# Will this change to a Trainium2 kernel pass its check?

The kernel runs 3 model parts in a row (ditxl, bertb, codegen350) on the 8 cores of one Trainium2 chip. It is written with Tile and Bass and kept as a source tree under src/, which a build step joins into one file. The check builds it, runs it in the instruction-level simulator with the race detector on, and compares the outputs with a reference. The source before the change passes.

## The change

~~~diff
--- a/src/bertb/ff.py
+++ b/src/bertb/ff.py
@@ -51,8 +51,6 @@
         dve.tensor_tensor(t.b_r[:, f, :], out, t.b_x1b[:, f, :], ALU.add).then_inc(s.bd_dve, 1)
 def ln(k):
     t, s = k.t, k.s
-    k.pe.wait_ge(s.ck_act, 6)
-    k.pe.wait_ge(s.ck_dve, 6)
     m = Norm(t.b_r[:], t.b_rb[:], t.b_c[:], t.b_sq[:], t.b_rstd[:], t.b_t[:], t.eps5[:], c.D, STATS, (s.bd_pe, s.bd_dve, s.bd_act), {"pe": 2, "dve": 1, "act": 0})
     norm(k, m, 2, t.b_y[:], t.b_cols[:, c.G_M : c.G_M + 6], t.b_cols[:, c.B_M : c.B_M + 6])
 
--- a/src/bertb/heads.py
+++ b/src/bertb/heads.py
@@ -3,7 +3,7 @@
 from src.bertb import qkv
 from src.ditxl.config import NT as N
 BASE = dict(pe=4 * N + 2, max=2 * N, row=2, exp=2 * N, pv=2, mix=4)
-def run(k):
+def run(k, before, fill):
     t, s, pe = k.t, k.s, k.pe
     a = attn.Heads(c.NT, c.E, c.AUG, c.SCALE, qkv.BANKS, (6, 7), (t.b_qT0, t.b_qT1), (t.b_kT0, t.b_kT1), t.b_vA, t.b_pT, t.b_nmax, t.b_rec, t.b_mix, BASE)
     pe.wait_ge(s.bq_act, 2)
@@ -13,6 +13,7 @@
             qkv.turn_v(k)
             pe.wait_ge(s.bq_act, 4)
         attn.s_tile(k, a, 0, i), attn.maximum(k, a, 0, i)
+    before()
     pe.wait_ge(s.up_act, 10)
-    attn.second_half(k, a)
+    attn.second_half(k, a, fill)
 
--- a/src/bertb/oproj.py
+++ b/src/bertb/oproj.py
@@ -16,7 +16,6 @@
     t, s, pe, dve = k.t, k.s, k.pe, k.dve
     ps = k.bank(TURN, dt=BF)[:, : c.KC * c.L].rearrange("p (f l) -> p f l", l=c.L)
     pe.wait_ge(s.x_bmix, exchange.RECV)
-    pe.wait_ge(s.ro_act, 2)
     for f in range(c.KC):
         last = pe.transpose(ps[:, f, :], t.b_mr[:, f, :], t.ident[: c.L, : c.L])
     last.then_inc(s.bo_pe, 1)
--- a/src/bertb/out.py
+++ b/src/bertb/out.py
@@ -12,5 +12,5 @@
     act.wait_ge(s.br_pe, 1)
     act.copy(t.b_out[:], ps).then_inc(s.br_act, 1)
     k.pool.wait_ge(s.br_act, 1)
-    exchange.to_rank0(k, lambda r: k.y1[c.L * r : c.L * (r + 1), :], t.b_out[:], s.x_y1_0)
+    exchange.to_rank0(k, lambda r: k.y1[c.L * r : c.L * (r + 1), :], t.b_out[:], s.x_y1_0, s.sent1, s.own1)
 
--- a/src/codegen350/keys.py
+++ b/src/codegen350/keys.py
@@ -8,23 +8,28 @@
 def key_t(k, b):
     v, i = tile(k, b)
     return v[:, i, :, :].rearrange("p h e -> p (h e)")
-def turn(k, g, bank):
-    s, pe, engine = k.s, k.pe, (k.act, k.dve)[g % 2]
-    first = c.GROUP * g
+ORDER = (6, 7, 8, 9, 10, 11, 0, 1, 2, 3, 4, 5)
+BANKS = (0, 6, 7)
+def turn(k, r):
+    s, pe, engine = k.s, k.pe, (k.act, k.dve)[r % 2]
+    first = c.GROUP * ORDER[r]
     v, i = tile(k, first)
     if i == 0:
         n = c.KEYS[first // c.PIECE]
         pe.wait_ge(k.ring[n % RING], 16 * (n // RING + 1))
-    if g >= 3:
-        pe.wait_ge((s.ck_act, s.ck_dve)[(g - 3) % 2], (g - 3) // 2 + 1)
-    ps = k.bank(bank, dt=BF)
+    if r >= 3:
+        pe.wait_ge((s.ck_act, s.ck_dve)[(r - 3) % 2], (r - 3) // 2 + 1)
+    ps = k.bank(BANKS[r % 3], dt=BF)
     for b in range(c.GROUP):
         last = pe.transpose(ps[:, 128 * b : 128 * b + 128], v[:, i + b, :, :].rearrange("p h e -> p (h e)"), k.t.ident[:])
     last.then_inc(s.ck_pe, 1)
-    engine.wait_ge(s.ck_pe, g + 1)
+    engine.wait_ge(s.ck_pe, r + 1)
     out, src = v[:, i : i + c.GROUP, :, :].rearrange("p b h e -> p b (h e)"), ps.rearrange("p (b n) -> p b n", n=128)
     if engine is k.act:
         engine.copy(out, src).then_inc(s.ck_act, 1)
     else:
         engine.tensor_copy(out, src).then_inc(s.ck_dve, 1)
+def turned(k, engine, n):
+    engine.wait_ge(k.s.ck_act, n // 2)
+    engine.wait_ge(k.s.ck_dve, n // 2)
 
--- a/src/codegen350/qkv.py
+++ b/src/codegen350/qkv.py
@@ -3,7 +3,6 @@
 from src.common.norm_t import Norm, affine, center, mean_pe, scaled, variance
 from src.common.stream import RING
 from src.codegen350 import config as c
-from src.codegen350.rot import ROT
 BANKS = {"q": 0, "k": 4, "v": 5, "qr": 1, "kr": 2}
 STATS = (6, 7)
 def hand_over(k):
@@ -39,8 +38,6 @@
         dve.wait_ge(s.cq_pe, i + 1)
         dve.tensor_copy(out[:], k.bank(BANKS[n])[:, : c.B]).then_inc(s.cq_dve, 1)
         pe.wait_ge(s.cq_dve, 2 + i)
-        if i == 0:
-            pe.wait_ge(s.cr_dve, ROT)
         pe.matmul(k.bank(BANKS[n + "r"])[:, : c.B], t.c_rot[:], out[:], start=True, stop=True).then_inc(s.cq_pe, 1)
     act.wait_ge(s.cq_pe, 3)
     act.copy(t.c_v[:], k.bank(BANKS["v"])[:, : c.B]).then_inc(s.cq_act, 1)
--- a/src/common/attn.py
+++ b/src/common/attn.py
@@ -82,15 +82,18 @@
     dve.reciprocal(a.rec[:], o[:, :, a.e : a.e + 1]).then_inc(s.at_mix, 1)
     dve.wait_ge(s.at_mix, a.b["mix"] + 2 * h + 1)
     dve.tensor_mul(a.mix[:, :, a.e * h : a.e * h + a.e], o[:, :, : a.e], a.rec[:].to_broadcast([128, n, a.e])).then_inc(s.at_mix, 1)
-def second_half(k, a):
-    n = a.n
+def second_half(k, a, fill=()):
+    n, fill = a.n, iter(fill)
+    more = lambda: next(fill, lambda: None)()
     row(k, a, 0)
     empty_row(k, a, 0, k.act)
     for i in range(n):
         s_tile(k, a, 1, i)
         maximum(k, a, 1, i)
+        more()
         t_tile(k, a, 0, i)
         exp(k, a, 0, i)
+        more()
         if i:
             pv(k, a, 0, i - 1)
     row(k, a, 1)
@@ -100,6 +103,7 @@
     for i in range(n):
         t_tile(k, a, 1, i)
         exp(k, a, 1, i)
+        more()
         if i:
             pv(k, a, 1, i - 1)
     pv(k, a, 1, n - 1)
--- a/src/common/exchange.py
+++ b/src/common/exchange.py
@@ -6,11 +6,11 @@
     k.pool.remote_dma_broadcast_einops(every, mine, sem, k.s.sent, repeat=pattern)
 def scatter(k, every, mine, sem, pattern, sent=None):
     k.pool.remote_dma_broadcast_einops(every, mine, sem, sent or k.s.sent, rearrange=pattern)
-def to_rank0(k, dst_of, src, sem):
+def to_rank0(k, dst_of, src, sem, sent, own):
     for arm in k.pool.switch_core_id(n=128):
         rank = arm.logical % 8
         if rank == 0:
-            k.pool.dma_start(dst_of(0), src).then_inc(k.s.own0, 16)
+            k.pool.dma_start(dst_of(0), src).then_inc(own, 16)
             continue
         here = logical_to_physical_core_id(arm.logical)
         there = logical_to_physical_core_id(arm.logical - rank)
@@ -19,13 +19,13 @@
             if mask >> bit & 1 and bin(engines).count("1") < TO0:
                 engines |= 1 << bit
         peer = CoreAddress.from_physical(there)
-        k.pool.remote_dma(dst_of(rank), src, sem, k.s.sent0, peer.pnc, peer.rid, engines)
-def wait_rank0(k, engine, sems, sends):
+        k.pool.remote_dma(dst_of(rank), src, sem, sent, peer.pnc, peer.rid, engines)
+def wait_rank0(engine, sems, sends, sent, own):
     for arm in engine.switch_core_id(n=128):
         if arm.logical % 8:
-            engine.wait_ge(k.s.sent0, sends * TO0)
+            engine.wait_ge(sent, sends * TO0)
             continue
-        engine.wait_ge(k.s.own0, 16 * sends)
+        engine.wait_ge(own, 16 * sends)
         for sem in sems:
             engine.wait_ge(sem, 7 * TO0)
 
--- a/src/common/kernel.py
+++ b/src/common/kernel.py
@@ -5,13 +5,13 @@
 BF, F32 = mybir.dt.bfloat16, mybir.dt.float32
 ALU, ACT, AX = mybir.AluOpType, mybir.ActivationFunctionType, mybir.AxisListType
 class Kernel:
-    def __init__(self, tc, ins, outs, sems, plan, slab, psum):
+    def __init__(self, tc, ins, outs, sems, plan, psum):
         nc = tc.nc
         self.tc, self.nc, self.ins, self.outs = tc, nc, ins, outs
         self.pe, self.act, self.dve, self.pool, self.sp = nc.tensor, nc.scalar, nc.vector, nc.gpsimd, nc.sync
         self.s = SimpleNamespace(**{n: tc.alloc_semaphore(n) for n in sems})
         self.t = place_all(nc, plan)
-        self.slab, self.psum = slab, psum
+        self.psum = psum
         self.ring = [getattr(self.s, n) for n in STREAM]
     def bank(self, b, n=1, dt=F32):
         v = self.psum[:, b * BANK : (b + n) * BANK]
--- a/src/common/sems.py
+++ b/src/common/sems.py
@@ -11,5 +11,5 @@
 CODEGEN350 = (
     "rows_c cr_pe cr_dve ck_pe ck_act ck_dve x_hand_c cl_pe cl_dve cl_act cq_pe cq_dve cq_act cs_pe cs_dve cs_act cf_pe cf_act cf_dve x_part x_out"
 ).split()
-NAMES = ["su_pool", "su_dve", "sent", "sent_ff", "sent0", "own0", "at_pe", "at_max", "at_row", "at_exp", "at_pv", "at_mix", *DITXL, *BERTB, *CODEGEN350, *STREAM]
+NAMES = ["su_pool", "su_dve", "end", "sent", "sent_ff", "sent0", "own0", "sent1", "own1", "at_pe", "at_max", "at_row", "at_exp", "at_pv", "at_mix", *DITXL, *BERTB, *CODEGEN350, *STREAM]
 
--- a/src/ditxl/ln1.py
+++ b/src/ditxl/ln1.py
@@ -13,20 +13,20 @@
 def turn(k, j):
     t, s, pe = k.t, k.s, k.pe
     pe.wait_ge(s.ln_nm, j + 1)
-    if j >= 3:
-        pe.wait_ge(s.ln_ev, j - 2)
-        pe.wait_ge(s.ln_evd, j - 2)
-    slot, xh = k.bank(2 * (j % 3), 2, BF), t.d_xh[:, j % 3, :].rearrange("n (p f) -> n p f", f=c.KC)
+    if j >= 2:
+        pe.wait_ge(s.ln_ev, j - 1)
+        pe.wait_ge(s.ln_evd, j - 1)
+    slot, xh = k.bank(3 * (j % 2), 3), t.d_xh[:, j % 3, :].rearrange("n (p f) -> n p f", f=c.KC)
     for f in range(c.KC):
-        at = 128 * f if f < 5 else 1024 + 128 * (f - 5)
-        last = pe.transpose(slot[:, at : at + 128], xh[:, :, f], t.ident[:])
+        last = pe.matmul(slot[:, 128 * f : 128 * f + 128], xh[:, :, f], t.ident[:], start=True, stop=True)
     last.then_inc(s.ln_tp, 1)
 def empty(k, j):
     t, s, act, dve = k.t, k.s, k.act, k.dve
-    slot = k.bank(2 * (j % 3), 2, BF)
+    slot = k.bank(3 * (j % 2), 3)[:, : 128 * c.KC].rearrange("p (f n) -> p f n", n=128)
     out = t.d_xT[:, :, 128 * j : 128 * j + 128]
     act.wait_ge(s.ln_tp, j + 1)
-    act.copy(out[:, 0:5, :], slot[:, 0:640].rearrange("p (f n) -> p f n", n=128)).then_inc(s.ln_ev, 1)
+    act.copy(out[:, 0:4, :], slot[:, 0:4, :])
+    act.copy(out[:, 8, :], slot[:, 8, :]).then_inc(s.ln_ev, 1)
     dve.wait_ge(s.ln_tp, j + 1)
-    dve.tensor_copy(out[:, 5:9, :], slot[:, 1024:1536].rearrange("p (f n) -> p f n", n=128)).then_inc(s.ln_evd, 1)
+    dve.tensor_copy(out[:, 4:8, :], slot[:, 4:8, :]).then_inc(s.ln_evd, 1)
 
--- a/src/ditxl/out.py
+++ b/src/ditxl/out.py
@@ -14,5 +14,5 @@
         act.copy(t.d_out[:, u, 128 * f0 : 128 * (f0 + n)], ps[:, : 128 * n]).then_inc(s.ro_act, 1)
     h = c.HALVES[u]
     k.pool.wait_ge(s.ro_act, 2 * u + 2)
-    exchange.to_rank0(k, lambda r: k.y0[384 * h + c.L * r : 384 * h + c.L * (r + 1), :], t.d_out[:, u, :], (s.x_y0_0, s.x_y0_1)[u])
+    exchange.to_rank0(k, lambda r: k.y0[384 * h + c.L * r : 384 * h + c.L * (r + 1), :], t.d_out[:, u, :], (s.x_y0_0, s.x_y0_1)[u], s.sent0, s.own0)
 
--- a/src/main.py
+++ b/src/main.py
@@ -1,7 +1,7 @@
 from concourse import mybir
 from src.common.kernel import Kernel
 from src.common.sems import NAMES
-from src.plan import PLAN, SLAB
+from src.plan import PLAN
 from src.schedule import program
 ALL = ("core_a", "core_b", "hbm")
 def input_shard_spec():
@@ -22,7 +22,7 @@
     return spec
 def tile_stack_ditxl_bertb_codegen350_kernel(tc, ins, outs):
     nc = tc.nc
-    with nc.sbuf_tensor("slab", [128, SLAB // 2], mybir.dt.bfloat16) as slab, nc.psum_tensor("banks", [128, 4096], mybir.dt.float32) as psum:
-        k = Kernel(tc, ins, outs, NAMES, PLAN, slab, psum)
+    with nc.psum_tensor("banks", [128, 4096], mybir.dt.float32) as psum:
+        k = Kernel(tc, ins, outs, NAMES, PLAN, psum)
         program(k)
 
--- a/src/plan.py
+++ b/src/plan.py
@@ -32,9 +32,10 @@
 K3, end = c.key(k3_at, 3, "oproj")
 PLAN = CONST + D_COLS + B_COLS + C_CONSTS + EARLY + D_FF + B_FF + C_VALUES + C_WEIGHTS + MIDDLE + B_OVER_WO + B_OVER_FF
 PLAN += C_WO + ROWS + B_ACTS + B_FIRST + C_ACTS + K0 + K1 + K2 + K3
-SLAB = END - BASE
-FREE = SLAB - end
+FREE = END - BASE - end
 assert values_end <= b_ff_at and k0_end <= MIDDLE_AT and weights_end <= k0_at and over_wo_end <= ff_at and wo_end <= ROWS_AT
 assert c_acts_end <= k2_at and acts_end <= FIRST_AT, (c_acts_end - k2_at, acts_end - FIRST_AT)
 assert FREE >= 0, FREE
+BEFORE = ("c_row", "c_cs", "c_one", "c_csc", "c_swap")
+LAST = {n for n, *_ in C_CONSTS + C_VALUES + C_WEIGHTS + C_WO + C_ACTS + K0 + K1 + K2 + K3 if n not in BEFORE} | {"ident", "ones", "eps5", "b_cols"}
 
--- a/src/schedule.py
+++ b/src/schedule.py
@@ -8,9 +8,10 @@
 from src.codegen350 import keys, rot, scores
 from src.codegen350 import load as cload
 from src.codegen350 import qkv as cqkv
+from src import stream_order as stream
+from src.plan import LAST
 from src.common import exchange, setup
 from src.ditxl import columns, down, heads, ln1, load, mod, oproj, out, own, qkv, stats, up
-from src.stream_order import stream
 BF = mybir.dt.bfloat16
 def start(k):
     k.act.preload_act_table_set("exp_and_others")
@@ -53,32 +54,41 @@
     down.total(k, 0, 1), bqkv.hand_over(k, 1)
     up.up(k, 1, 0)
     down.total(k, 0, 2)
+    up.up(k, 1, 1)
 def bertb(k):
     bqkv.fixed(k)
     boproj.residual(k)
     bqkv.products(k), bqkv.empty(k)
-    up.up(k, 1, 1), up.up(k, 1, 2)
-    bheads.run(k)
+    bheads.run(k, lambda: up.up(k, 1, 2), [lambda m=m: down.down(k, 1, m, m + 1) for m in range(9)])
     boproj.send_mix(k, 8)
+    k.pe.wait_ge(k.s.at_mix, 8)
+    for r in range(4):
+        keys.turn(k, r)
     rot.ranks(k), rot.masks(k)
-    down.down(k, 1, 0, 9)
-    out.rows(k, 0)
+    keys.turned(k, k.pe, 4)
     boproj.project(k), boproj.ln(k)
     down.residual(k, 1)
     for p in range(3):
         down.total(k, 1, p)
-    out.rows(k, 1)
+    out.rows(k, 0), out.rows(k, 1)
     ff.up(k), ff.residual(k)
-    rot.rotation(k, 0)
-    k.pe.wait_ge(k.s.cr_dve, 22)
-    for g in range(keys.GROUPS):
-        keys.turn(k, g, (0, 6, 7)[g % 3])
-    ff.down(k), ff.ln(k)
+    for r in range(4, 8):
+        keys.turn(k, r)
+    ff.down(k)
+    keys.turned(k, k.pe, 8)
+    ff.ln(k)
     cqkv.hand_over(k)
     bout.rows(k)
+    rot.rotation(k, 1)
+    k.pe.wait_ge(k.s.br_act, 1)
+    k.pe.wait_ge(k.s.bd_act, 5)
+    for r in range(8, 12):
+        keys.turn(k, r)
 def codegen350(k):
     cqkv.zero(k)
+    keys.turned(k, k.pe, 12)
     cqkv.ln(k)
+    k.pe.wait_ge(k.s.cr_dve, rot.ROT)
     cqkv.products(k)
     scores.scores(k), scores.maximum(k)
     cff.up(k)
@@ -87,21 +97,26 @@
     scores.values(k)
     cff.share(k), cff.finish(k)
 def program(k):
-    tc, nc = k.tc, k.nc
+    tc, nc, s, t = k.tc, k.nc, k.s, k.t
     k.y0, k.y1 = nc.dram_tensor("y0_rows", [768, 1152], BF), nc.dram_tensor("y1_rows", [384, 768], BF)
-    with tc.tile_critical(name="layers"):
-        stream(k)
+    def store(*pairs):
+        for arm in tc.SwitchCoreId([mybir.EngineType.SP], n=128):
+            if arm.logical % 8 == 0:
+                for out, src in pairs:
+                    nc.sync.dma_start(out, src)
+    with tc.tile_critical(name="ditxl_bertb"):
+        stream.before_codegen(k)
         start(k)
         ditxl(k)
         bertb(k)
+        exchange.wait_rank0(k.sp, [s.x_y0_0, s.x_y0_1], 2, s.sent0, s.own0)
+    store((k.outs[0][:, :], k.y0[:, :]))
+    with tc.tile_critical(name="codegen350", done={(s.end, 1): [v[:] for n, v in vars(t).items() if n in LAST] + [k.psum[:]]}):
+        stream.in_codegen(k)
         codegen350(k)
-        k.dve.wait_ge(k.s.x_out, exchange.RECV)
-        k.pool.wait_ge(k.s.sent, 17 * exchange.SENT)
-        k.pool.wait_ge(k.s.sent_ff, 6 * exchange.SENT)
-        exchange.wait_rank0(k, k.sp, [k.s.x_y0_0, k.s.x_y0_1, k.s.x_y1_0], 3)
-    for arm in tc.SwitchCoreId([mybir.EngineType.SP], n=128):
-        if arm.logical % 8 == 0:
-            nc.sync.dma_start(k.outs[0][:, :], k.y0[:, :])
-            nc.sync.dma_start(k.outs[1][:, :], k.y1[:, :])
-            nc.sync.dma_start(k.outs[2].rearrange("t (r f) -> t r f", r=8), k.t.c_y[:])
+        exchange.wait_rank0(k.sp, [s.x_y1_0], 1, s.sent1, s.own1)
+        k.pool.wait_ge(s.x_out, exchange.RECV)
+        k.pool.wait_ge(s.sent, 17 * exchange.SENT)
+        k.pool.memset(t.c_nm[:], 0.0).then_inc(s.end, 1)
+    store((k.outs[1][:, :], k.y1[:, :]), (k.outs[2].rearrange("t (r f) -> t r f", r=8), t.c_y[:]))
 
--- a/src/stream_order.py
+++ b/src/stream_order.py
@@ -2,7 +2,7 @@
 from src.codegen350 import load as g
 from src.common.exchange import RECV
 from src.ditxl import load as d
-def stream(k):
+def before_codegen(k):
     s, wait = k.s, k.sp.wait_ge
     d.first(k)
     d.second(k)
@@ -25,6 +25,8 @@
     wait(s.sent_ff, 96)
     g.qkv(k)
     g.values(k, 0), g.values(k, 1)
+def in_codegen(k):
+    s, wait = k.s, k.sp.wait_ge
     wait(s.x_hand_c, RECV)
     g.values(k, 2), g.values(k, 3)
     wait(s.bu_pe, 3)
~~~

## Review

The diff reorders PE work in src/schedule.py, splits one critical into two and drops several waits. Which calls stood in which order in src/schedule.py before the change, around the hunks of bertb?

~~~text
$ cat -n src/schedule.py | sed -n '1,80p'
1	from concourse import mybir
2	from src.bertb import ff, qkv as bqkv
3	from src.bertb import heads as bheads
4	from src.bertb import load as bload
5	from src.bertb import oproj as boproj
6	from src.bertb import out as bout
7	from src.codegen350 import ff as cff
8	from src.codegen350 import keys, rot, scores
9	from src.codegen350 import load as cload
10	from src.codegen350 import qkv as cqkv
11	from src.common import exchange, setup
12	from src.ditxl import columns, down, heads, ln1, load, mod, oproj, out, own, qkv, stats, up
13	from src.stream_order import stream
14	BF = mybir.dt.bfloat16
15	def start(k):
16	    k.act.preload_act_table_set("exp_and_others")
17	    setup.constants(k)
18	    qkv.fixed(k)
19	    load.rows(k)
20	    bload.rows(k)
21	    cload.rows(k)
22	    stats.own(k, 6)
23	    mod.silu(k, 7)
24	    k.act.preload_act_table_set("natural_log_exp_and_others")
25	    mod.first(k, 7)
26	    columns.columns(k, 4)
27	    columns.second_biases(k)
28	    stats.columns(k, 6)
29	    for j in range(7):
30	        if j < 6:
31	            ln1.scale(k, j), ln1.turn(k, j)
32	        if j:
33	            ln1.empty(k, j - 1)
34	        if j == 2:
35	            mod.first_total(k, 7)
36	    mod.apply_first(k)
37	def ditxl(k):
38	    heads.run(k)
39	    mod.second_total(k, 0)
40	    oproj.send_mix(k)
41	    own.own_rows(k, 2)
42	    bqkv.columns(k, 6)
43	    for u in range(2):
44	        oproj.project(k, u)
45	        oproj.ln2(k, u)
46	        oproj.send_h2(k, u)
47	    for p in range(3):
48	        up.up(k, 0, p)
49	    down.residual(k, 0)
50	    down.down(k, 0, 0, 7)
51	    down.total(k, 0, 0), bqkv.hand_over(k, 0)
52	    down.down(k, 0, 7, 9)
53	    down.total(k, 0, 1), bqkv.hand_over(k, 1)
54	    up.up(k, 1, 0)
55	    down.total(k, 0, 2)
56	def bertb(k):
57	    bqkv.fixed(k)
58	    boproj.residual(k)
59	    bqkv.products(k), bqkv.empty(k)
60	    up.up(k, 1, 1), up.up(k, 1, 2)
61	    bheads.run(k)
62	    boproj.send_mix(k, 8)
63	    rot.ranks(k), rot.masks(k)
64	    down.down(k, 1, 0, 9)
65	    out.rows(k, 0)
66	    boproj.project(k), boproj.ln(k)
67	    down.residual(k, 1)
68	    for p in range(3):
69	        down.total(k, 1, p)
70	    out.rows(k, 1)
71	    ff.up(k), ff.residual(k)
72	    rot.rotation(k, 0)
73	    k.pe.wait_ge(k.s.cr_dve, 22)
74	    for g in range(keys.GROUPS):
75	        keys.turn(k, g, (0, 6, 7)[g % 3])
76	    ff.down(k), ff.ln(k)
77	    cqkv.hand_over(k)
78	    bout.rows(k)
79	def codegen350(k):
80	    cqkv.zero(k)
~~~

It showed the old order: out.rows(0) at line 65 before boproj.project, all keys.turn at lines 74-75 before ff.down. After the change turns 0 to 3 run before project, and project loses its wait on ro_act. Which PSUM banks does each function in src/bertb take, and which constants name them?

~~~text
$ grep -rnE 'k\.bank\(|^[A-Z_0-9, ]*(BANK|TURN|STATS|SLOT|OUT|UP|ROT|RES)[A-Z_0-9]* *=|^[A-Z][A-Z_0-9, ]* = [({0-9]' src/bertb
src/bertb/ff.py:5:UP, DOWN, STATS = (1, 2, 3), (4, 5), (6, 7)
src/bertb/ff.py:12:        out = k.bank(UP[q])[:, : PER * c.L]
src/bertb/ff.py:40:            out = k.bank(DOWN[f // 3])[:, c.L * (f % 3) : c.L * (f % 3) + c.L]
src/bertb/ff.py:50:        out = k.bank(DOWN[g])[:, : 3 * c.L].rearrange("p (f l) -> p f l", l=c.L)
src/bertb/config.py:1:D, T, E, FF = 768, 384, 64, 3072
src/bertb/config.py:2:KC, NT, L = 6, 3, 48
src/bertb/config.py:3:AUG = 64
src/bertb/config.py:4:SCALE = 0.125
src/bertb/config.py:5:EPS = 1e-5
src/bertb/config.py:6:HC = 24
src/bertb/config.py:9:B_V, B_O, G_A, B_A, B_DOWN, G_M, B_M, B_Q, B_K = 0, 6, 12, 18, 24, 30, 36, 42, 44
src/bertb/config.py:10:C_GA, C_BA, C_UP, C_DOWN, ROWS = 46, 54, 62, 66, 74
src/bertb/config.py:11:BROWS, WQKV, WO = 20, 22, 25
src/bertb/config.py:12:WUP, WDN = (26, 27, 28, 29), (30, 31, 32, 36)
src/bertb/load.py:3:ROW_DMAS = 11
src/bertb/qkv.py:6:BANKS = (0, 4, 5)
src/bertb/qkv.py:12:    ps = k.bank(bank, dt=BF)[:, : c.ROWS]
src/bertb/qkv.py:39:            ps = k.bank(BANKS[i])[:, : c.T]
src/bertb/qkv.py:48:    ps = [k.bank(b)[:, : c.T] for b in BANKS]
src/bertb/qkv.py:64:    ps = k.bank(BANKS[2], dt=BF)[:, : c.T]
src/bertb/out.py:4:BANK = 0
src/bertb/out.py:8:    ps = k.bank(BANK, dt=BF)[: c.L, : c.D]
src/bertb/oproj.py:6:TURN, GROUP, STATS = 0, (4, 5), (6, 7)
src/bertb/oproj.py:17:    ps = k.bank(TURN, dt=BF)[:, : c.KC * c.L].rearrange("p (f l) -> p f l", l=c.L)
src/bertb/oproj.py:28:        out = k.bank(GROUP[g])[:, : 3 * c.L]
~~~

It is open what guards bank use in project once the ro_act wait is gone. Which banks, waits and increments stand in project and ln of src/bertb/oproj.py?

~~~text
$ cat -n src/bertb/oproj.py | sed -n '1,60p'
1	from src.common import exchange
2	from src.common.kernel import ALU, BF
3	from src.common.norm_t import Norm, norm
4	from src.common.stream import RING
5	from src.bertb import config as c
6	TURN, GROUP, STATS = 0, (4, 5), (6, 7)
7	def residual(k):
8	    t, s, dve = k.t, k.s, k.dve
9	    dve.wait_ge(s.rd_dve, 7)
10	    dve.wait_ge(s.bc_dve, 1)
11	    dve.tensor_tensor(t.b_xb[:], t.d_y[:, 0, : c.KC, :], t.b_cols[:, c.B_O : c.B_O + 6].unsqueeze(2).to_broadcast([128, c.KC, c.L]), ALU.add).then_inc(s.bo_dve, 1)
12	def send_mix(k, at_mix):
13	    k.pool.wait_ge(k.s.at_mix, at_mix)
14	    exchange.scatter(k, k.t.b_mr[:], k.t.b_mix[:], k.s.x_bmix, "R (S b) i f -> S (i b) R f")
15	def project(k):
16	    t, s, pe, dve = k.t, k.s, k.pe, k.dve
17	    ps = k.bank(TURN, dt=BF)[:, : c.KC * c.L].rearrange("p (f l) -> p f l", l=c.L)
18	    pe.wait_ge(s.x_bmix, exchange.RECV)
19	    pe.wait_ge(s.ro_act, 2)
20	    for f in range(c.KC):
21	        last = pe.transpose(ps[:, f, :], t.b_mr[:, f, :], t.ident[: c.L, : c.L])
22	    last.then_inc(s.bo_pe, 1)
23	    dve.wait_ge(s.bo_pe, 1)
24	    dve.tensor_tensor(t.b_mT[:], ps, t.b_cols[:, c.B_V : c.B_V + 6].unsqueeze(2).to_broadcast([128, c.KC, c.L]), ALU.add).then_inc(s.bo_dve, 1)
25	    pe.wait_ge(k.ring[c.WO % RING], 16 * (c.WO // RING + 1))
26	    pe.wait_ge(s.bo_dve, 2)
27	    for g in range(2):
28	        out = k.bank(GROUP[g])[:, : 3 * c.L]
29	        for m in range(3):
30	            f = 3 * g + m
31	            for j in range(c.KC):
32	                last = pe.matmul(out[:, c.L * m : c.L * m + c.L], t.b_wo[:, j, 128 * f : 128 * f + 128], t.b_mT[:, j, :], start=j == 0, stop=j == c.KC - 1)
33	        last.then_inc(s.bo_pe, 1)
34	        dve.wait_ge(s.bo_pe, 2 + g)
35	        f = slice(3 * g, 3 * g + 3)
36	        dve.tensor_tensor(t.b_r[:, f, :], out.rearrange("p (f l) -> p f l", l=c.L), t.b_xb[:, f, :], ALU.add).then_inc(s.bo_dve, 1)
37	def ln(k):
38	    t, s = k.t, k.s
39	    m = Norm(t.b_r[:], t.b_rb[:], t.b_c[:], t.b_sq[:], t.b_rstd[:], t.b_t[:], t.eps5[:], c.D, STATS, (s.bo_pe, s.bo_dve, s.bo_act), {"pe": 3, "dve": 2, "act": 0})
40	    norm(k, m, 2, t.b_x1[:], t.b_cols[:, c.G_A : c.G_A + 6], t.b_cols[:, c.B_A : c.B_A + 6])
~~~

project writes bank 0 in line 21 and dve reads it in line 24; banks 4 and 5 follow, ln takes 6 and 7. keys.turn in the diff also takes 0, 6, 7; turns 0 to 3 are closed by turned(4). out.rows(k, 0) now comes after: which banks does it write in src/ditxl/out.py, and after which waits?

~~~text
$ cat -n src/ditxl/out.py | sed -n '1,20p'
1	from src.common import exchange
2	from src.common.kernel import BF
3	from src.ditxl import config as c
4	BANKS = ((0, 4), (1, 2))
5	def rows(k, u):
6	    t, s, pe, act = k.t, k.s, k.pe, k.act
7	    pe.wait_ge(s.rd_dve, 10 * u + 10)
8	    for i, (b, f0, n) in enumerate(((BANKS[u][0], 0, 5), (BANKS[u][1], 5, 4))):
9	        ps = k.bank(b, dt=BF)[: c.L, :]
10	        for f in range(n):
11	            last = pe.transpose(ps[:, 128 * f : 128 * f + 128], t.d_y[:, u, f0 + f, :], t.ident[:])
12	        last.then_inc(s.ro_pe, 1)
13	        act.wait_ge(s.ro_pe, 2 * u + i + 1)
14	        act.copy(t.d_out[:, u, 128 * f0 : 128 * (f0 + n)], ps[:, : 128 * n]).then_inc(s.ro_act, 1)
15	    h = c.HALVES[u]
16	    k.pool.wait_ge(s.ro_act, 2 * u + 2)
17	    exchange.to_rank0(k, lambda r: k.y0[384 * h + c.L * r : 384 * h + c.L * (r + 1), :], t.d_out[:, u, :], (s.x_y0_0, s.x_y0_1)[u])
~~~

Hazards so far: bank reuse among turns, project, out.rows and down.down; lost waits on ck and ro_act; counts in fill. down.down now runs inside bheads.run through more() in src/common/attn.py. Which banks do the heads use, and on what waits does each step depend?

~~~text
$ cat -n src/common/attn.py | sed -n '1,80p'
1	from src.common.kernel import ACT, ALU, AX
2	class Heads:
3	    def __init__(self, n, e, aug, scale, slots, o_banks, qT, kT, vA, pT, nmax, rec, mix, base):
4	        self.n, self.e, self.aug, self.scale, self.slots, self.o_banks = n, e, aug, scale, slots, o_banks
5	        self.qT, self.kT, self.vA, self.pT, self.nmax, self.rec, self.mix = qT, kT, vA, pT, nmax, rec, mix
6	        self.b = base
7	def slot(k, a, r):
8	    return k.bank(a.slots[r % 3], 2 if a.n > 4 else 1)
9	def spans(a):
10	    return [(x, min(512, 128 * a.n - x)) for x in range(0, 128 * a.n, 512)]
11	def s_tile(k, a, h, i):
12	    s, pe, n, b = k.s, k.pe, a.n, a.b
13	    if h == 0 and i >= 3:
14	        pe.wait_ge(s.at_max, b["max"] + i - 2)
15	    elif h == 1 and i == 0:
16	        pe.wait_ge(s.at_max, b["max"] + n - 1)
17	    elif h == 1 and i == 1:
18	        pe.wait_ge(s.at_row, b["row"] + 1)
19	    elif h == 1:
20	        pe.wait_ge(s.at_exp, b["exp"] + i - 1)
21	    r = i if h == 0 else n + 1 + 2 * i
22	    ps = slot(k, a, r)
23	    for x, w in spans(a):
24	        last = pe.matmul(ps[:, x : x + w], a.qT[h][:, 128 * i : 128 * i + 128], a.kT[h][:, x : x + w], start=True, stop=True)
25	    last.then_inc(s.at_pe, 1)
26	def maximum(k, a, h, i):
27	    s, dve, n = k.s, k.dve, a.n
28	    r = i if h == 0 else n + 1 + 2 * i
29	    dve.wait_ge(s.at_pe, a.b["pe"] + r + 1)
30	    dve.reduce_max(a.nmax[:, h * n + i : h * n + i + 1], slot(k, a, r)[:, : 128 * n], axis=AX.X, negate=True).then_inc(s.at_max, 1)
31	def row(k, a, h):
32	    s, pe, n, b = k.s, k.pe, a.n, a.b
33	    r = n if h == 0 else 3 * n + 1
34	    pe.wait_ge(s.at_max, b["max"] + n * (h + 1))
35	    if h == 1:
36	        pe.wait_ge(s.at_exp, b["exp"] + n - 1)
37	    ps = slot(k, a, r)
38	    for i in range(n):
39	        last = pe.matmul(ps[a.aug : a.aug + 1, 128 * i : 128 * i + 128], a.nmax[:, h * n + i : h * n + i + 1], k.t.ident[:], start=True, stop=True)
40	    last.then_inc(s.at_pe, 1)
41	def empty_row(k, a, h, engine):
42	    n = a.n
43	    r = n if h == 0 else 3 * n + 1
44	    engine.wait_ge(k.s.at_pe, a.b["pe"] + r + 1)
45	    out, ps = a.qT[h][a.aug : a.aug + 1, :], slot(k, a, r)[a.aug : a.aug + 1, : 128 * n]
46	    (engine.copy(out, ps) if engine is k.act else engine.tensor_copy(out, ps)).then_inc(k.s.at_row, 1)
47	def t_tile(k, a, h, i):
48	    s, pe, n, b = k.s, k.pe, a.n, a.b
49	    if i == 0:
50	        pe.wait_ge(s.at_row, b["row"] + h + 1)
51	    if h == 0:
52	        pe.wait_ge(s.at_max, b["max"] + n + i)
53	    elif i == 1:
54	        pe.wait_ge(s.at_exp, b["exp"] + n)
55	    elif i >= 3:
56	        pe.wait_ge(s.at_exp, b["exp"] + n + i - 2)
57	    r = n + 2 + 2 * i if h == 0 else 3 * n + 2 + i
58	    ps = slot(k, a, r)
59	    for x, w in spans(a):
60	        last = pe.matmul(ps[:, x : x + w], a.kT[h][:, 128 * i : 128 * i + 128], a.qT[h][:, x : x + w], start=True, stop=True)
61	    last.then_inc(s.at_pe, 1)
62	def exp(k, a, h, i):
63	    s, act, n = k.s, k.act, a.n
64	    r = n + 2 + 2 * i if h == 0 else 3 * n + 2 + i
65	    act.wait_ge(s.at_pe, a.b["pe"] + r + 1)
66	    act.activation(a.pT[:, h, i, :], slot(k, a, r)[:, : 128 * n], ACT.Exp, scale=a.scale).then_inc(s.at_exp, 1)
67	def pv(k, a, h, i):
68	    s, pe, n = k.s, k.pe, a.n
69	    pe.wait_ge(s.at_exp, a.b["exp"] + h * n + i + 1)
70	    w = a.e + 1
71	    o = k.bank(a.o_banks[h])
72	    for j in range(n):
73	        last = pe.matmul(o[:, w * j : w * j + w], a.pT[:, h, i, 128 * j : 128 * j + 128], a.vA[:, i, h, :w], start=i == 0 and j == 0, stop=i == n - 1, skip_group_check=True)
74	    if i == n - 1:
75	        last.then_inc(s.at_pv, 1)
76	def finish(k, a, h):
77	    s, dve, n, w = k.s, k.dve, a.n, a.e + 1
78	    o = k.bank(a.o_banks[h])[:, : n * w].rearrange("p (j w) -> p j w", w=w)
79	    dve.wait_ge(s.at_pv, a.b["pv"] + h + 1)
80	    if h == 1:
~~~

The down.down pieces in the fill list of src/schedule.py come from src/ditxl/down.py. Which banks and semaphores do down.down, residual and total use, and how do they depend on the order of the pieces?

~~~text
$ cat -n src/ditxl/down.py | sed -n '1,70p'
1	from src.common import exchange
2	from src.common.kernel import ALU
3	from src.common.stream import RING
4	from src.ditxl import config as c
5	BANKS = ((0, 4, 5), (1, 2, 3))
6	SUM_BANKS = ((0, 4, 5), (1, 2, 3))
7	def down(k, u, first, last_chunk):
8	    t, s, pe, dve = k.t, k.s, k.pe, k.dve
9	    if first == 0:
10	        if u == 0:
11	            for i in (c.WDN, c.WDN + 1):
12	                pe.wait_ge(k.ring[i % RING], 16 * (i // RING + 1))
13	            pe.wait_ge(s.op_act, 12)
14	        else:
15	            pe.wait_ge(s.up_act, 10)
16	            dve.wait_ge(s.sent_ff, 3 * exchange.SENT)
17	    for m in range(first, last_chunk):
18	        if m >= 3:
19	            pe.wait_ge(s.dn_dve, 9 * u + m - 2)
20	        ps = k.bank(BANKS[u][m % 3])[:, :384]
21	        for j, n in enumerate(c.CHUNKS):
22	            if m == 0:
23	                pe.wait_ge(s.up_act, 5 * u + j + 1)
24	            mm = pe.matmul(ps, t.d_wdn[:n, j, 128 * m : 128 * m + 128], t.d_hid[:n, j, :], start=j == 0, stop=j == 4)
25	        mm.then_inc(s.dn_pe, 1)
26	        dve.wait_ge(s.dn_pe, 9 * u + m + 1)
27	        dve.tensor_copy(t.d_part[:, :, m, :], ps.rearrange("p (s l) -> p s l", s=8)).then_inc(s.dn_dve, 1)
28	        if m % 3 == 2:
29	            p = m // 3
30	            k.pool.wait_ge(s.dn_dve, 9 * u + m + 1)
31	            f = slice(m - 2, m + 1)
32	            exchange.scatter(k, t.d_pr[:, u, :, f, :], t.d_part[:, :, f, :], getattr(s, f"x_ff_{u}{p}"), "R p S m l -> S p R m l", s.sent_ff)
33	def residual(k, u):
34	    t, dve = k.t, k.dve
35	    dve.tensor_tensor(t.d_r[:, u], t.d_r[:, u], t.d_mbd[:].unsqueeze(2).to_broadcast([128, c.KC, c.L]), ALU.add).then_inc(k.s.rd_dve, 1)
36	def total(k, u, p):
37	    t, s, pe, dve = k.t, k.s, k.pe, k.dve
38	    ps = k.bank(SUM_BANKS[u][p])[:, : 3 * c.L]
39	    f = slice(3 * p, 3 * p + 3)
40	    pe.wait_ge(getattr(s, f"x_ff_{u}{p}"), exchange.RECV)
41	    pe.wait_ge(s.dn_dve, 9 * u + 7 + p)
42	    for r in range(8):
43	        mm = pe.matmul(ps, t.ident[:], t.d_pr[:, u, r, f, :], start=r == 0, stop=r == 7)
44	    mm.then_inc(s.rd_pe, 1)
45	    dve.wait_ge(s.rd_pe, 3 * u + p + 1)
46	    if p == 0:
47	        dve.wait_ge(s.rd_dve, 10 * u + 1)
48	    for m in range(3):
49	        j = 3 * p + m
50	        dve.scalar_tensor_tensor(t.d_y[:, u, j, :], ps[:, c.L * m : c.L * m + c.L], t.d_mod[:, 3, j : j + 1], t.d_r[:, u, j, :], ALU.mult, ALU.add).then_inc(s.rd_dve, 1)
~~~

Lines 4-14 of src/ditxl/out.py: banks 0 and 4 for u=0, 1 and 2 for u=1, emptied by act with ro_act. Nine down pieces match nine more() calls if NT is 3, and banks 1-3 miss banks 0,4,5,6,7 of the heads. Which waits in src/bertb/ff.py guard banks 1-3 and 4-5 against the late act copies?

~~~text
$ cat -n src/bertb/ff.py | sed -n '1,58p'
1	from src.common.kernel import ACT, ALU
2	from src.common.norm_t import Norm, norm
3	from src.common.stream import RING
4	from src.bertb import config as c
5	UP, DOWN, STATS = (1, 2, 3), (4, 5), (6, 7)
6	PER = c.HC // 3
7	def up(k):
8	    t, s, pe, act = k.t, k.s, k.pe, k.act
9	    pe.wait_ge(s.rows_u, 16)
10	    pe.wait_ge(s.ro_act, 4)
11	    for q in range(3):
12	        out = k.bank(UP[q])[:, : PER * c.L]
13	        for i in range(PER):
14	            m = PER * q + i
15	            if m % 6 == 0:
16	                n = c.WUP[m // 6]
17	                w = (t.b_wup0, t.b_wup1, t.b_wup2, t.b_wup3)[m // 6]
18	                pe.wait_ge(k.ring[n % RING], 16 * (n // RING + 1))
19	            o = out[:, c.L * i : c.L * i + c.L]
20	            pe.matmul(o, t.b_up[:], t.ident[: c.HC, m : m + 1].to_broadcast([c.HC, c.L]), start=True, stop=False)
21	            for j in range(c.KC):
22	                if m == 0:
23	                    pe.wait_ge(s.bo_dve, 7 + j)
24	                last = pe.matmul(o, w[:, j, 128 * (m % 6) : 128 * (m % 6) + 128], t.b_x1[:, j, :], start=False, stop=j == c.KC - 1)
25	        last.then_inc(s.bu_pe, 1)
26	        act.wait_ge(s.bu_pe, q + 1)
27	        act.activation(t.b_hid[:, PER * q : PER * q + PER, :], out.rearrange("p (m l) -> p m l", l=c.L), ACT.Gelu_apprx_tanh).then_inc(s.bu_act, 1)
28	def residual(k):
29	    t, s, dve = k.t, k.s, k.dve
30	    dve.wait_ge(s.bo_dve, 12)
31	    dve.tensor_tensor(t.b_x1b[:], t.b_x1[:], t.b_cols[:, c.B_DOWN : c.B_DOWN + 6].unsqueeze(2).to_broadcast([128, c.KC, c.L]), ALU.add).then_inc(s.bd_dve, 1)
32	def down(k):
33	    t, s, pe, dve = k.t, k.s, k.pe, k.dve
34	    for q in range(3):
35	        pe.wait_ge(s.bu_act, q + 1)
36	        for n in ((0, 1), (2,), (3,))[q]:
37	            n = c.WDN[n]
38	            pe.wait_ge(k.ring[n % RING], 16 * (n // RING + 1))
39	        for f in range(c.KC):
40	            out = k.bank(DOWN[f // 3])[:, c.L * (f % 3) : c.L * (f % 3) + c.L]
41	            for j in range(PER * q, PER * q + PER):
42	                w = (t.b_wdn0, t.b_wdn1, t.b_wdn2, t.b_wdn3)[j // 6]
43	                last = pe.matmul(out, w[:, j % 6, 128 * f : 128 * f + 128], t.b_hid[:, j, :], start=j == 0 and f % 3 == 0, stop=j == c.HC - 1, skip_group_check=True)
44	            if q == 2 and f % 3 == 2:
45	                last.then_inc(s.bd_pe, 1)
46	    dve.wait_ge(s.bd_dve, 1)
47	    for g in range(2):
48	        dve.wait_ge(s.bd_pe, g + 1)
49	        f = slice(3 * g, 3 * g + 3)
50	        out = k.bank(DOWN[g])[:, : 3 * c.L].rearrange("p (f l) -> p f l", l=c.L)
51	        dve.tensor_tensor(t.b_r[:, f, :], out, t.b_x1b[:, f, :], ALU.add).then_inc(s.bd_dve, 1)
52	def ln(k):
53	    t, s = k.t, k.s
54	    k.pe.wait_ge(s.ck_act, 6)
55	    k.pe.wait_ge(s.ck_dve, 6)
56	    m = Norm(t.b_r[:], t.b_rb[:], t.b_c[:], t.b_sq[:], t.b_rstd[:], t.b_t[:], t.eps5[:], c.D, STATS, (s.bd_pe, s.bd_dve, s.bd_act), {"pe": 2, "dve": 1, "act": 0})
57	    norm(k, m, 2, t.b_y[:], t.b_cols[:, c.G_M : c.G_M + 6], t.b_cols[:, c.B_M : c.B_M + 6])
~~~

turn takes bank 0 at r=6, ff.down takes bank 4, both last read by act copies of rows(0). Which lines anywhere wait on or raise ro_act, ro_pe, ck_act, ck_dve, cr_dve, cr_pe, br_act, bd_act, up_act or own0?

~~~text
$ grep -rnE 'ro_act|ro_pe|ck_(act|dve|pe)|cr_(dve|pe)|br_act|bd_act|up_act|own0|hbm_act|bf_act' src
src/ditxl/down.py:15:            pe.wait_ge(s.up_act, 10)
src/ditxl/down.py:23:                pe.wait_ge(s.up_act, 5 * u + j + 1)
src/ditxl/up.py:11:        pe.wait_ge(s.up_act, 5)
src/ditxl/up.py:24:        act.activation(t.d_hid[:n, m, :], k.bank(BANKS[m])[:n, :384], ACT.Gelu_apprx_tanh, bias=t.d_cols[:n, c.B_UP + m : c.B_UP + m + 1]).then_inc(s.up_act, 1)
src/ditxl/out.py:12:        last.then_inc(s.ro_pe, 1)
src/ditxl/out.py:13:        act.wait_ge(s.ro_pe, 2 * u + i + 1)
src/ditxl/out.py:14:        act.copy(t.d_out[:, u, 128 * f0 : 128 * (f0 + n)], ps[:, : 128 * n]).then_inc(s.ro_act, 1)
src/ditxl/out.py:16:    k.pool.wait_ge(s.ro_act, 2 * u + 2)
src/schedule.py:73:    k.pe.wait_ge(k.s.cr_dve, 22)
src/common/exchange.py:13:            k.pool.dma_start(dst_of(0), src).then_inc(k.s.own0, 16)
src/common/exchange.py:28:        engine.wait_ge(k.s.own0, 16 * sends)
src/common/sems.py:4:    "x_mix0 x_mix1 op_pe op_dve op_act x_h2_00 x_h2_01 x_h2_02 x_h2_10 x_h2_11 x_h2_12 up_pe up_act dn_pe dn_dve "
src/common/sems.py:6:    "ro_pe ro_act x_y0_0 x_y0_1"
src/common/sems.py:9:    "rows_b rows_u bc_pe bc_dve bf_dve x_hand0 x_hand1 bq_pe bq_act bq_dve x_bmix bo_pe bo_dve bo_act bu_pe bu_act bd_pe bd_dve bd_act br_pe br_act x_y1_0"
src/common/sems.py:12:    "rows_c cr_pe cr_dve ck_pe ck_act ck_dve x_hand_c cl_pe cl_dve cl_act cq_pe cq_dve cq_act cs_pe cs_dve cs_act cf_pe cf_act cf_dve x_part x_out"
src/common/sems.py:14:NAMES = ["su_pool", "su_dve", "sent", "sent_ff", "sent0", "own0", "at_pe", "at_max", "at_row", "at_exp", "at_pv", "at_mix", *DITXL, *BERTB, *CODEGEN350, *STREAM]
src/bertb/ff.py:10:    pe.wait_ge(s.ro_act, 4)
src/bertb/ff.py:54:    k.pe.wait_ge(s.ck_act, 6)
src/bertb/ff.py:55:    k.pe.wait_ge(s.ck_dve, 6)
src/bertb/ff.py:56:    m = Norm(t.b_r[:], t.b_rb[:], t.b_c[:], t.b_sq[:], t.b_rstd[:], t.b_t[:], t.eps5[:], c.D, STATS, (s.bd_pe, s.bd_dve, s.bd_act), {"pe": 2, "dve": 1, "act": 0})
src/bertb/heads.py:16:    pe.wait_ge(s.up_act, 10)
src/bertb/out.py:13:    act.copy(t.b_out[:], ps).then_inc(s.br_act, 1)
src/bertb/out.py:14:    k.pool.wait_ge(s.br_act, 1)
src/bertb/oproj.py:19:    pe.wait_ge(s.ro_act, 2)
src/codegen350/rot.py:7:        dve.memset(t.c_first[:], one).then_inc(s.cr_dve, 1)
src/codegen350/rot.py:8:        dve.memset(t.c_fr[:], one).then_inc(s.cr_dve, 1)
src/codegen350/rot.py:15:        dve.memset(out, value).then_inc(s.cr_dve, 1)
src/codegen350/rot.py:16:    dve.memset(t.c_hrow[:, 0, 64:128], 0.0).then_inc(s.cr_dve, 1)
src/codegen350/rot.py:17:    dve.memset(t.c_hrow[:, 1, 0:64], 0.0).then_inc(s.cr_dve, 1)
src/codegen350/rot.py:21:    dve.wait_ge(s.cr_dve, 13)
src/codegen350/rot.py:25:            dve.tensor_copy(t.c_row[:, 0, at], t.c_cs[:, 0, :]).then_inc(s.cr_dve, 1)
src/codegen350/rot.py:26:            dve.tensor_scalar(t.c_row[:, 1, at], t.c_cs[:, 1, :], -1.0 if odd else 1.0, None, ALU.mult).then_inc(s.cr_dve, 1)
src/codegen350/rot.py:27:    pe.wait_ge(s.cr_dve, 21)
src/codegen350/rot.py:31:    last.then_inc(s.cr_pe, 1)
src/codegen350/rot.py:33:    dve.wait_ge(s.cr_pe, 1)
src/codegen350/rot.py:34:    dve.tensor_copy(t.c_csc[:], ps).then_inc(s.cr_dve, 1)
src/codegen350/rot.py:35:    dve.tensor_copy(t.c_swap[:, :, 0], pairs[:, :, 1]).then_inc(s.cr_dve, 1)
src/codegen350/rot.py:36:    dve.tensor_copy(t.c_swap[:, :, 1], pairs[:, :, 0]).then_inc(s.cr_dve, 1)
src/codegen350/rot.py:37:    dve.wait_ge(s.cr_dve, 24)
src/codegen350/rot.py:38:    dve.tensor_scalar(t.c_swap[:], t.c_swap[:], t.c_csc[:, 1:2], None, ALU.mult).then_inc(s.cr_dve, 1)
(49 lines in all)
~~~

ff.up line 10 waits ro_act 4, so banks 0, 1, 2, 4 of the late copies are free before turn 4 and ff.down. Key pieces are now read in another order, and the SP stream is split at values(k, 2). Which loads stand ahead of and behind the split, on which semaphores, and where do the key pieces stand?

~~~text
$ cat -n src/stream_order.py | sed -n '1,50p'
1	from src.bertb import load as b
2	from src.codegen350 import load as g
3	from src.common.exchange import RECV
4	from src.ditxl import load as d
5	def stream(k):
6	    s, wait = k.s, k.sp.wait_ge
7	    d.first(k)
8	    d.second(k)
9	    b.first(k)
10	    b.up(k, 0)
11	    wait(s.x_mix0, RECV)
12	    wait(s.at_pv, 2)
13	    b.up(k, 1), b.up(k, 2)
14	    wait(s.x_h2_02, RECV)
15	    b.up(k, 3), b.down(k, 0)
16	    wait(s.x_hand1, RECV)
17	    wait(s.op_pe, 10)
18	    b.down(k, 1), b.down(k, 2), g.keys(k, 2), g.keys(k, 3), g.keys(k, 0)
19	    wait(s.x_bmix, RECV)
20	    wait(s.up_pe, 10)
21	    wait(s.dn_pe, 18)
22	    b.down(k, 3)
23	    g.keys(k, 1), g.out(k)
24	    wait(s.rd_pe, 6)
25	    wait(s.sent_ff, 96)
26	    g.qkv(k)
27	    g.values(k, 0), g.values(k, 1)
28	    wait(s.x_hand_c, RECV)
29	    g.values(k, 2), g.values(k, 3)
30	    wait(s.bu_pe, 3)
31	    g.ff(k)
~~~

Piece numbers, bytes and the rest of PSUM use in src/codegen350 are still to be seen. From src/codegen350: which piece, ring number, tile and bank does each line name?

~~~text
$ grep -rnE 'KEYS|PIECE|GROUPS?\b|VALS|k\.bank\(|BANK|k_at|^def (rotation|hand_over|zero|key)|k\.ring|ROT\b|c_nm' src/codegen350
src/codegen350/ff.py:8:    pe.wait_ge(k.ring[c.WUP % RING], 16 * (c.WUP // RING + 1))
src/codegen350/ff.py:9:    ps = k.bank(HID)[:, : 4 * c.B].rearrange("p (m b) -> p m b", m=4)
src/codegen350/ff.py:17:    ps = k.bank(HID)[:, : 4 * c.B].rearrange("p (m b) -> p m b", m=4)
src/codegen350/ff.py:23:        pe.wait_ge(k.ring[n % RING], 16 * (n // RING + 1))
src/codegen350/ff.py:27:        o, at = k.bank(SHARE[a])[: c.B, :], slice(512 * a, 512 * a + 512)
src/codegen350/ff.py:32:        o, at = k.bank(SHARE[a])[: c.B, :], slice(512 * a, 512 * a + 512)
src/codegen350/ff.py:39:        o, at = k.bank(SHARE[a])[: c.B, :], slice(512 * a, 512 * a + 512)
src/codegen350/ff.py:42:    act.copy(t.c_part[:, :512], k.bank(SHARE[0])[: c.B, :]).then_inc(s.cf_act, 1)
src/codegen350/ff.py:44:    dve.tensor_copy(t.c_part[:, 512:], k.bank(SHARE[1])[: c.B, :]).then_inc(s.cf_dve, 1)
src/codegen350/ff.py:50:    ps = k.bank(SUM)[: c.B, :128]
src/codegen350/config.py:6:PIECE = 24
src/codegen350/config.py:7:GROUP = 8
src/codegen350/config.py:8:KEYS, WO, WQKV, VALUES, WUP, WDN = (35, 37, 33, 34), 38, 39, (42, 43, 44, 45), 46, 47
src/codegen350/plan.py:3:from src.codegen350.config import B, D, E, KC, PIECE, XC
src/codegen350/plan.py:5:CACHE = [128, PIECE, 2, E]
src/codegen350/plan.py:14:def key(at, i, first):
src/codegen350/plan.py:33:        ("c_z", h, BF, "cqkv", "cattn"), ("c_sb", [128, 2, B], BF, "cattn", "cattn"), ("c_nm", [B, 2], F32, "cattn", "cattn"),
src/codegen350/plan.py:34:        ("c_nmax", [B, 2], BF, "cattn", "cattn"), ("c_mrow", [1, 2, B], BF, "cattn", "cattn"), ("c_p", [128, 2, B], BF, "cattn", "cattn"),
src/codegen350/scores.py:8:    ps = k.bank(S)[:, : 2 * c.B].rearrange("p (h b) -> p h b", h=2)
src/codegen350/scores.py:17:    tp = k.bank(TURN, dt=BF)[: c.B, :256].rearrange("b (h n) -> b h n", h=2)
src/codegen350/scores.py:18:    own = k.bank(SELF)[: c.B, :2]
src/codegen350/scores.py:26:    dve.reduce_max(t.c_nm[:], tp, axis=AX.X, negate=True).then_inc(s.cs_dve, 1)
src/codegen350/scores.py:28:    dve.scalar_tensor_tensor(t.c_nmax[:], own, -1.0, t.c_nm[:], ALU.mult, ALU.min).then_inc(s.cs_dve, 1)
src/codegen350/scores.py:29:    row = k.bank(ROW)[0:1, : 2 * c.B].rearrange("p (h b) -> p h b", h=2)
src/codegen350/scores.py:32:        last = pe.matmul(row[:, h, :], t.c_nmax[:, h : h + 1], t.ident[: c.B, : c.B], start=True, stop=True)
src/codegen350/scores.py:38:    ps, sp = k.bank(S)[:, : 2 * c.B], k.bank(SP)[:, : c.B]
src/codegen350/scores.py:49:    den = k.bank(DEN)[:, : c.B]
src/codegen350/scores.py:50:    out = k.bank(OUT)[:, : 2 * c.B].rearrange("p (h b) -> p h b", h=2)
src/codegen350/scores.py:56:        if b % c.PIECE == 0:
src/codegen350/scores.py:57:            n = c.VALUES[b // c.PIECE]
src/codegen350/scores.py:58:            pe.wait_ge(k.ring[n % RING], 16 * (n // RING + 1))
src/codegen350/scores.py:59:        v = (t.c_v0, t.c_v1, t.c_v2, t.c_v3)[b // c.PIECE][:, b % c.PIECE, :, :]
src/codegen350/load.py:8:    src = k.ins["codegen350_" + name][c.PIECE * i : c.PIECE * (i + 1)]
src/codegen350/load.py:10:def keys(k, i):
src/codegen350/load.py:11:    piece(k, "k_past", i, (k.t.c_k0, k.t.c_k1, k.t.c_k2, k.t.c_k3)[i], c.KEYS[i])
src/codegen350/rot.py:18:def rotation(k, bank):
src/codegen350/rot.py:28:    ps = k.bank(bank)[:, 0:2]
src/codegen350/rot.py:42:ROT = 26
src/codegen350/qkv.py:6:from src.codegen350.rot import ROT
src/codegen350/qkv.py:7:BANKS = {"q": 0, "k": 4, "v": 5, "qr": 1, "kr": 2}
(58 lines in all)
~~~

Pieces 33, 34, 35 load before x_bmix and 37 after it, matching ORDER. Open: piece 37 is now waited after cqkv.hand_over, while piece 45 issues on x_hand_c; d_y and d_out placement; bd_act 5; bank 4 in ln1. What are RING, the placements, the ln_nm writers, bank 4 readers and norm act increments?

~~~text
$ grep -rnE 'RING = |STREAM = |\("(d_y|d_out|d_hid|d_wdn|c_row|c_cs|c_csc|c_rot|b_mr|b_mix|b_out|c_k[0-9]|c_v0|d_xh|c_hrow)"|ln_nm|m\.act|inc\(m|sems\[|act.*then_inc\(.*\b(a|sa|act)\b|^def columns|^def place|^def piece|bc_pe|co_pe|FIRST_AT|MIDDLE_AT =|ROWS_AT =|bank\(bank' src
src/ditxl/stats.py:15:    ps = k.bank(bank)[:2, : 2 * c.L]
src/ditxl/stats.py:23:def columns(k, bank):
src/ditxl/stats.py:26:    ps = k.bank(bank)[:, : 2 * c.NT]
src/ditxl/plan.py:5:def columns(at):
src/ditxl/plan.py:21:    x, at = run(at, ("d_x", [128, NT, D], BF, "load", "ln1"), ("d_xh", [128, 3, D], BF, "ln1", "ln1"))
src/ditxl/plan.py:32:    return run(at, ("d_wo", [128, KC, D], BF, "load", "oproj"), ("d_wup", [128, KC, 576], BF, "load", "battn"), ("d_wdn", [128, 5, D], BF, "load", "nout"))
src/ditxl/plan.py:44:        ("d_h2", ch, BF, f, "upn"), ("d_out", [L, 2, D], BF, "upn", "nout"), ("d_r", ch, F32, f, "nout"), ("d_y", ch, BF, "dnc", "boproj"),
src/ditxl/plan.py:50:        ("d_h2a", [128, 2, 8, KC, L], BF, "oproj", "battn"), ("d_hid", [128, 5, 384], BF, "upc", "dnn"),
src/ditxl/columns.py:4:def columns(k, bank):
src/ditxl/columns.py:7:    ps = k.bank(bank, dt=BF)[:, : c.ROWS]
src/ditxl/columns.py:8:    k.pe.transpose(ps, t.d_rows[:], t.ident[: c.ROWS, : c.ROWS]).then_inc(s.co_pe, 1)
src/ditxl/columns.py:9:    k.dve.wait_ge(s.co_pe, 1)
src/ditxl/mod.py:10:    ps = k.bank(bank, dt=BF)[:, :2]
src/ditxl/mod.py:26:    ps = k.bank(bank)
src/ditxl/mod.py:45:        last = pe.matmul(k.bank(bank)[:, :n], every[:, r, :], t.ident_f[:n, :n], start=r == 0, stop=r == 7)
src/ditxl/mod.py:54:    ps = k.bank(bank)
src/ditxl/mod.py:82:    dve.tensor_add(t.d_mod[:].rearrange("p m f -> p (m f)"), k.bank(bank)[:, : c.M2], t.d_bm[:]).then_inc(s.md_dve, 1)
src/ditxl/own.py:6:    ps = k.bank(bank, dt=BF)[:, : c.KC * 2 * c.L].rearrange("p (f h l) -> p f h l", h=2, l=c.L)
src/ditxl/ln1.py:12:    dve.tensor_scalar(t.d_xh[:, j % 3, :], t.d_x[:, j, :], t.d_mc[:, j, 0:1], t.d_rs[:, j : j + 1], ALU.subtract, ALU.mult).then_inc(s.ln_nm, 1)
src/ditxl/ln1.py:15:    pe.wait_ge(s.ln_nm, j + 1)
src/common/norm_t.py:12:        k.act.copy(m.rb[:, n * g : n * g + n, :], m.r[:, n * g : n * g + n, :]).then_inc(m.act, 1)
src/common/norm_t.py:18:            k.pe.wait_ge(m.act, m.base["act"] + i // n + 1)
src/common/norm_t.py:20:    last.then_inc(m.pe, 1)
src/common/norm_t.py:26:    k.dve.scalar_tensor_tensor(m.c, ps, 1.0 / m.width, m.r, ALU.mult, ALU.subtract, reverse1=True).then_inc(m.dve, 1)
src/common/norm_t.py:28:    k.act.activation(m.sq, m.c, ACT.Square, scale=float(m.width) ** -0.5).then_inc(m.act, 1)
src/common/norm_t.py:31:    k.pe.wait_ge(m.act, m.base["act"] + groups + 1)
src/common/norm_t.py:34:    last.then_inc(m.pe, 1)
src/common/norm_t.py:36:    k.act.activation(m.rstd, ps, ACT.Ln, bias=m.eps).then_inc(m.act, 1)
src/common/norm_t.py:37:    k.act.wait_ge(m.act, m.base["act"] + groups + 2)
src/common/norm_t.py:38:    k.act.activation(m.rstd, m.rstd, ACT.Exp, scale=-0.5).then_inc(m.act, 1)
src/common/norm_t.py:40:    k.dve.wait_ge(m.act, m.base["act"] + groups + 3)
src/common/norm_t.py:41:    k.dve.tensor_mul(m.t, m.c, m.rstd.unsqueeze(1).to_broadcast([128, m.chunks, m.tokens])).then_inc(m.dve, 1)
src/common/norm_t.py:46:        k.dve.tensor_scalar(out[:, j, :], m.t[:, i, :], gain[:, j : j + 1], bias[:, j : j + 1], ALU.mult, ALU.add).then_inc(m.dve, 1)
src/common/arena.py:25:def place_all(nc, plan):
src/common/stream.py:1:RING = 10
src/common/sems.py:3:    "rows_m rows_1 rows_d co_pe co_dve md_pe md_act md_dve md_h md_ha x_m1 x_m2 sd_pe sd_dve sd_act x_st ln_nm ln_ev ln_evd ln_tp qk_pe qk_act qk_dve own_pe own_dve "
src/common/sems.py:9:    "rows_b rows_u bc_pe bc_dve bf_dve x_hand0 x_hand1 bq_pe bq_act bq_dve x_bmix bo_pe bo_dve bo_act bu_pe bu_act bd_pe bd_dve bd_act br_pe br_act x_y1_0"
src/plan.py:15:EARLY, MIDDLE_AT = d.early(EARLY_AT)
src/plan.py:21:MIDDLE, ROWS_AT = d.middle(MIDDLE_AT)
src/plan.py:27:ROWS, FIRST_AT = d.rows(ROWS_AT)
(55 lines in all)
~~~

RING is 10, so 37 shares with 47, issued after bu_pe 3 as before; norm raises act groups plus 3, giving 5 for 2. The d_out entry lives upn to nout, d_y dnc to boproj, d_hid upc to dnn. With down pieces moved into the heads, which tiles and stages stand beside d_part, d_pr and the bertb attention tiles?

~~~text
$ grep -rnE '"(battn|dnn|dnc|nout|boproj|upn|bqkv|rot|keys|bff|bout|cqkv)"|STAGES|PHASES|EARLY_AT|_AT\b.*=|^END|, at = |_at = |return run|overlap' src
src/ditxl/plan.py:7:    return run(
src/ditxl/plan.py:9:        ("d_rows", [ROWS, 128], BF, "load", "ln1"), ("d_cols", [128, ROWS], F32, "ln1", "nout"), ("d_bm", [128, M2], F32, "ln1", "attn"),
src/ditxl/plan.py:15:        ("d_mod", [128, 4, KC], F32, "attn", "nout"), ("d_mbo", col, F32, "attn", "oproj"), ("d_mbd", col, F32, "attn", "nout"),
src/ditxl/plan.py:21:    x, at = run(at, ("d_x", [128, NT, D], BF, "load", "ln1"), ("d_xh", [128, 3, D], BF, "ln1", "ln1"))
src/ditxl/plan.py:23:    xt, at = run(at, ("d_xT", [128, KC, T], BF, "ln1", "ln1"), ("d_wm1", [128, 128 * M1], BF, "load", "ln1"), ("d_wm1b", [16, 128 * M1], BF, "load", "ln1"))
src/ditxl/plan.py:25:    rest, at = run(
src/ditxl/plan.py:32:    return run(at, ("d_wo", [128, KC, D], BF, "load", "oproj"), ("d_wup", [128, KC, 576], BF, "load", "battn"), ("d_wdn", [128, 5, D], BF, "load", "nout"))
src/ditxl/plan.py:44:        ("d_h2", ch, BF, f, "upn"), ("d_out", [L, 2, D], BF, "upn", "nout"), ("d_r", ch, F32, f, "nout"), ("d_y", ch, BF, "dnc", "boproj"),
src/ditxl/plan.py:48:    return run(
src/ditxl/plan.py:50:        ("d_h2a", [128, 2, 8, KC, L], BF, "oproj", "battn"), ("d_hid", [128, 5, 384], BF, "upc", "dnn"),
src/ditxl/plan.py:51:        ("d_part", [128, 8, KC, L], BF, "dnc", "nout"), ("d_pr", [128, 2, 8, KC, L], BF, "oproj", "nout"),
src/common/arena.py:6:PHASES = ["load", "ln1", "qkv", "attn", "oproj", "upc", "dnc", "upn", "bqkv", "battn", "dnn", "nout", "boproj", "bup", "bdn", "bout", "cqkv", "cattn", "cout"]
src/common/arena.py:20:    rows = [(n, o, o + nbytes(s, d), PHASES.index(a), PHASES.index(z)) for n, s, d, o, a, z in plan]
src/plan.py:8:CONST, at = run(
src/plan.py:12:D_COLS, at = d.columns(at)
src/plan.py:13:B_COLS, at = b.columns(at)
src/plan.py:14:C_CONSTS, EARLY_AT = c.consts(at)
src/plan.py:15:EARLY, MIDDLE_AT = d.early(EARLY_AT)
src/plan.py:16:D_FF, b_ff_at = d.ff(EARLY_AT)
src/plan.py:17:B_FF, k0_at = b.ff(b_ff_at)
src/plan.py:19:C_VALUES, values_end = c.values(EARLY_AT)
src/plan.py:21:MIDDLE, ROWS_AT = d.middle(MIDDLE_AT)
src/plan.py:22:ff_at = MIDDLE_AT + 20736
src/plan.py:24:B_OVER_FF, k1_at = b.over_ff(ff_at)
src/plan.py:25:K1, wo_at = c.key(k1_at, 1, "boproj")
src/plan.py:27:ROWS, FIRST_AT = d.rows(ROWS_AT)
src/plan.py:29:B_FIRST, k2_at = b.first(FIRST_AT)
src/plan.py:31:K2, k3_at = c.key(k2_at, 2, "oproj")
src/plan.py:37:assert values_end <= b_ff_at and k0_end <= MIDDLE_AT and weights_end <= k0_at and over_wo_end <= ff_at and wo_end <= ROWS_AT
src/bertb/plan.py:6:    return run(at, ("b_rows", [ROWS, 128], BF, "load", "qkv"), ("b_cols", [128, ROWS], F32, "qkv", "cout"), ("b_up", [HC, 128], BF, "load", "bup"))
src/bertb/plan.py:9:    return run(
src/bertb/plan.py:11:        ("b_wqkv", [128, 3, KC, 128], BF, "load", "bqkv"), ("b_wo", [128, KC, D], BF, "load", "boproj"), ("b_pT", [128, 2, NT, T], BF, "battn", "battn"),
src/bertb/plan.py:15:    return run(at, ("b_wup2", UP, BF, "oproj", "bup"), ("b_wup3", UP, BF, "oproj", "bup"), ("b_wdn0", DN, BF, "oproj", "bdn"))
src/bertb/plan.py:17:    return run(at, ("b_wdn1", DN, BF, "upc", "bdn"), ("b_wdn2", DN, BF, "upc", "bdn"), ("b_out", [L, D], BF, "bout", "bout"))
src/bertb/plan.py:19:    return run(at, ("b_wdn3", DN, BF, "boproj", "bdn"), ("b_hid", [128, HC, L], BF, "bup", "bdn"), ("b_x1b", [128, KC, L], F32, "boproj", "bdn"))
src/bertb/plan.py:22:    return run(
src/bertb/plan.py:24:        ("b_xa", [128, 8, KC, L], BF, "upc", "bqkv"),
src/bertb/plan.py:25:        *((f"b_{n}{h}", [128, T], BF, "upc", "battn") for n in ("qT", "kT") for h in range(2)),
src/bertb/plan.py:26:        ("b_vT", [128, T], BF, "bqkv", "bqkv"), ("b_vA", [128, NT, 2, E + 1], BF, "upc", "battn"),
src/bertb/plan.py:27:        ("b_nmax", [128, 2 * NT], BF, "battn", "battn"), ("b_rec", [128, NT, 1], F32, "battn", "battn"),
(61 lines in all)
~~~

The phase list and plans showed d_part living dnc to nout and d_pr oproj to nout, so both are reserved through battn. d_out and d_y stand in the middle or rows lists. No line shows the tail of scores or Tile's handling of done, so those stay open. Does the changed kernel pass the check?

## Verdict

1. Project loses its ro_act 2 wait, while rows(0) moves behind it. Bank 0 (oproj.py:21) is read by dve at line 24, and PE waits bo_dve 2 at line 26. Keys turns 0-3 are closed by turned(4). Later, ff.py:10 waits ro_act 4 before turn 6 takes bank 0 and ff.down takes bank 4.
2. Nine down pieces run inside the heads, with nine more() calls for NT 3. They use banks 1-3 (down.py:5); heads use 0, 4, 5, 6, 7. The wait up_act 10 precedes them. d_part and d_pr are reserved through battn and nout.
3. Turns 4-7 use banks 6, 7, 0, 6, closed by turned(8) before ff.ln. Turns 8-11 wait br_act 1 and bd_act 5; norm_t raises groups 2 plus 3, that is 5. turned(12) guards cqkv.ln, and cr_dve 26 now guards its products.
4. ORDER fits the stream: pieces 33, 34, 35, then 37. RING is 10; 47 shares with 37 and is issued after bu_pe 3, and the old turns also stood behind ff.up.
5. In ln1 bank 4 is now used at j=1; columns.py:9 is on dve, as is ln_nm at ln1.py:12, and start calls columns first.
6. Weightiest: the split with done, the missing slab and the c_nm memset. The stream's loads keep their order on SP and no key load lies behind the split. Tile's handling of done was not read and stays open; it likely holds.

Forecast: passes.

## The check

~~~text
tile_stack_ditxl_bertb_codegen350.py: 42 modules, 1659 lines
Relative error of output 0 in the simulator: 2.426e-03
Relative error of output 1 in the simulator: 5.659e-03
Relative error of output 2 in the simulator: 7.353e-03
1 passed
~~~

## What the pass rests on

The check passed, so the list of closed hazards stands, though a pass shows no reason. The wait that the new order of turns 0 to 3 before project leans on is keys.turned(k, k.pe, 4) in src/schedule.py. Does taking it away let project overwrite bank 0 while dve still copies turn 3?

keys.turned(k, k.pe, 4) makes PE wait for ck_act 2 and ck_dve 2 before boproj.project. Turn 3 transposes into bank 0 (BANKS[0]) and dve copies it out, raising ck_dve to 2. project transposes into bank 0 too (TURN, oproj.py:20), after a wait on x_bmix alone, which the peers' earlier sends raise and which is not ordered after that copy. Without the line nothing read orders the PE write behind the dve read of bank 0, so the race detector should report it.

~~~diff
--- a/src/schedule.py
+++ b/src/schedule.py
@@ -65,7 +65,6 @@
     for r in range(4):
         keys.turn(k, r)
     rot.ranks(k), rot.masks(k)
-    keys.turned(k, k.pe, 4)
     boproj.project(k), boproj.ln(k)
     down.residual(k, 1)
     for p in range(3):
~~~

Data race: the detector should report a RaceCondition in PSUM bank 0 between the PE transpose of project at oproj.py and the dve copy of turn 3 in keys.py.

~~~text
tile_stack_ditxl_bertb_codegen350.py: 42 modules, 1658 lines
E   concourse.bass_interp.WorkerRaceCondition: Worker process crashed during simulation: 3 (exit code 1), 4 (exit code 1), 6 (exit code 1), 8 (exit code 1)
E   Worker 3 raised bass_rust.PsumBankConflict: PSUM bank conflict (core 2): PE WRITE(banks) and the earlier DVE READ(banks) both use PSUM bank 0, partitions 0-31, and nothing orders them: the earlier instruction is DVE instruction #161 and engine PE is only synchronized with DVE instructions through #159. Two engines may not access one 2048-byte PSUM bank within the same 32-partition quadrant at the same time, reads included and whether or not their bytes overlap (here partitions 0-127 on DVE and 0-127 on PE): the bank is one single-ported RAM per partition and the hardware does not arbitrate. On trn2 the NEFF runs to completion and NRT reports TRAINIUM_NC_ERROR_TYPE_PSUM_COLLISION (NRT_EXEC_COMPLETED_WITH_ERR, code 1004), a colliding read can return corrupted data and a colliding Activation or DVE write is mostly dropped; measured for every pairing of a PE write, an Activation read or write and a DVE read or write in one block, clean across quadrants and across banks. Order the two with a semaphore wait, or put them on different banks. (neuron-cc's scheduler fences such pairs, in a
E   Prior Instruction I-3147 : DVE TensorCopy wait:S[ck_pe]>=4 out=[dt.bfloat16@timed_kernel/c_k3_250_set:[[3072, 128], [1, 1024]]] in=[dt.bfloat16@banks_set:[[8192, 128], [1, 1024]]]  update:S[ck_dve]++1 layer=timed_kernel
E   Current Instruction I-3546 :  PE Matmult wait:S[x_bmix]>=16 out=[dt.bfloat16@banks_set:[[8192, 128], [1, 48]]] in=[dt.bfloat16@timed_kernel/ident_94_set:[[128, 48], [1, 48]], dt.bfloat16@timed_kernel/b_mr_205_set:[[1024, 48], [1, 128]]] start_tensor_calc=True stop_tensor_calc=True is_transpose=True tile_size=(64, 128) tile_position=(0, 0)  layer=timed_kernel
E   Prior READ AP: PhysicalAccessPattern(ap=[[8192, 128], [1, 1024]], offset=0, dtype=dt.bfloat16, dynamic_ap_info=None, memref='banks', memsetref='banks_set', shape_register=None, bass_ap=None)
E   Current WRITE AP: PhysicalAccessPattern(ap=[[8192, 128], [1, 48]], offset=0, dtype=dt.bfloat16, dynamic_ap_info=None, memref='banks', memsetref='banks_set', shape_register=None, bass_ap=None)
E   Prior Instruction Traceback:
E     File "test_sim_stack_ditxl_bertb_codegen350.py", line 1161, in test_tile_stack_ditxl_bertb_codegen350
E       _rtest()
E     File "test_sim_stack_ditxl_bertb_codegen350.py", line 867, in test_tile_stack_ditxl_bertb_codegen350
E       _ret = tile_stack_ditxl_bertb_codegen350_kernel(tc, ins, outs)
E     File "src/main.py:27, in tile_stack_ditxl_bertb_codegen350_kernel
E       schedule__program(k)
E     File "src/schedule.py:110, in schedule__program
E       schedule__bertb(k)
E     File "src/schedule.py:66, in schedule__bertb
E       codegen350_keys__turn(k, r)
E     File "src/codegen350/keys.py:31, in codegen350_keys__turn
E       engine.tensor_copy(out, src).then_inc(s.ck_dve, 1)
E   Current Instruction Traceback:
E     File "test_sim_stack_ditxl_bertb_codegen350.py", line 1161, in test_tile_stack_ditxl_bertb_codegen350
E       _rtest()
E     File "test_sim_stack_ditxl_bertb_codegen350.py", line 867, in test_tile_stack_ditxl_bertb_codegen350
E       _ret = tile_stack_ditxl_bertb_codegen350_kernel(tc, ins, outs)
E     File "src/main.py:27, in tile_stack_ditxl_bertb_codegen350_kernel
E       schedule__program(k)
E     File "src/schedule.py:110, in schedule__program
E       schedule__bertb(k)
E     File "src/schedule.py:68, in schedule__bertb
E       bertb_oproj__project(k), bertb_oproj__ln(k)
E     File "src/bertb/oproj.py:20, in bertb_oproj__project
E       last = pe.transpose(ps[:, f, :], t.b_mr[:, f, :], t.ident[: bertb_config__L, : bertb_config__L])
E   (The other workers' errors are in this exception's `raised`, and on stderr.)
1 failed
~~~

## Why

In the changed src/schedule.py, turns 0 to 3 of src/codegen350/keys.py run before boproj.project, and turn 3 shares PSUM bank 0 with project's transposes. Between them, keys.turned(k, k.pe, 4) makes PE wait for ck_act 2 and ck_dve 2. With that line removed the check failed: PE's write to bank 0 was unordered with the dve copy of turn 3. The runs do not isolate the other moved orders, the dropped waits or the split critical.

The try's forecast placed the collision rightly but named a RaceCondition; worker 3 raised PsumBankConflict.

In both passing versions, PE waited for the preceding copy out of bank 0 before project's transposes, on ro_act 2 before the change and on ck_dve 2 after it; the version without such a wait failed.

Read before the verdict: src/schedule.py:1-80, src/bertb/oproj.py:1-60, src/ditxl/out.py:1-20, src/common/attn.py:1-80, src/ditxl/down.py:1-70, src/bertb/ff.py:1-58, src/stream_order.py:1-50.
